# Will this change to a Trainium2 kernel pass its check?

The kernel runs 3 model parts in a row (wan, longf, mobilellm) on the 8 cores of one Trainium2 chip. It is written with Tile and Bass and kept as a source tree under src/, which a build step joins into one file. The check builds it, runs it in the instruction-level simulator with the race detector on, and compares the outputs with a reference. The source before the change passes.

## The change

~~~diff
--- a/src/common/exchange.py
+++ b/src/common/exchange.py
@@ -29,7 +29,7 @@
 class Net:
     def __init__(self, tc):
         self.tc, self.nc, self.open, self.shared = tc, tc.nc, {}, {}
-        self.lines, self.turn, self.pairs = 0, 0, [[], []]
+        self.lines, self.turn, self.pairs, self.owed = 0, 0, [[], []], []
     def _peer(self, arm, rank, to, n):
         p = get_cc_xor_peer_info(arm.logical, rank ^ to, node_id_4=arm.node_id_4)
         return dict(pid=p.peer_pid, routing_id=p.peer_routing_id, dma_engine_mask=_mask(p.peer_dma_mask, n))
@@ -70,7 +70,10 @@
             engine.clobber_nop([engine.lower_ap(d if _is_ap(d) else d[:]) for d in t.dsts])
             engine.nop().then_inc(here, 1)
         t.dsts = []
+    def owe(self, name):
+        self.owed.append(name)
     def retire(self, engine, *names):
+        names, self.owed = [*self.owed, *names], []
         ts = [self.open.pop(name) for name in names]
         srcs, gone = [s for t in ts for s in t.srcs], self.local(f"gone_{engine.engine.name}")
         with self.tc.tile_critical(done={(gone, 1): srcs}):
--- a/src/common/order.py
+++ b/src/common/order.py
@@ -12,9 +12,11 @@
         for _ in range(n or 0):
             next(stage, None)
 def pipeline(n, *steps):
-    for i in range(n + max(skew for skew, _ in steps)):
-        for skew, work in steps:
-            if 0 <= i - skew < n:
-                work(i - skew)
+    for i in range(n + max(step[0] for step in steps if step)):
+        for step in steps:
+            if step is None:
+                yield
+            elif 0 <= i - step[0] < n:
+                step[1](i - step[0])
         yield
 
--- a/src/common/residual.py
+++ b/src/common/residual.py
@@ -9,10 +9,9 @@
         net.land(t, ctx.nc.vector)
         add(c, part, recv)
     for c in range(chunks + 1 + lag):
-        ps = product(c) if c < chunks else None
         if late is not None:
             send(c - 1, late)
-        late = ps
+        late = product(c) if c < chunks else None
         if c > lag:
             join(c - lag - 1)
         if c == chunks + lag:
--- a/src/common/softmax.py
+++ b/src/common/softmax.py
@@ -15,12 +15,14 @@
     nc = ctx.nc
     nc.vector.reciprocal(st[:, 3:4], st[:, 2:3])
     nc.vector.tensor_scalar(p, p, st[:, 3:4], None, op0=ALU.mult)
-def flip(ctx, ring, p, blocks, out, copy):
+def transposes(ctx, ring, p, blocks):
     nc, m, n = ctx.nc, p.shape[0], blocks[0][1]
     ps = ctx.banks.take(ring, (128, len(blocks), m), BF16)
     for b, (a, _) in enumerate(blocks):
         nc.tensor.transpose(ps[:n, b, :], p[:, a:a + n], ctx.consts.ident[:m, :m])
-    copy(out, ps[:n, :, :])
+    return ps[:n, :, :]
+def flip(ctx, ring, p, blocks, out, copy):
+    copy(out, transposes(ctx, ring, p, blocks))
 def masked_scores(ctx, ps, q, keys, mask):
     nc, m = ctx.nc, ps.shape[0]
     for k, at, n in keys:
--- a/src/wan/attention.py
+++ b/src/wan/attention.py
@@ -1,13 +1,13 @@
 from src.common.matmul import accumulate
 from src.common.order import pipeline
-from src.common.softmax import divide, exponents, flip
+from src.common.softmax import divide, exponents, transposes
 from src.common.types import F32
 from src.common.vectors import wide
 from src.wan.config import HEADS, T
 S, TR, AV = (4, 6), (3,), (2,)
 def attend(ctx, keys, values, mix):
     nc, a, vec = ctx.nc, ctx.arena, ctx.vecs["wan"]
-    q, rq, ps, p, pT, st, out = a["qT"], a["rq"], {}, {}, {}, {}, {}
+    q, rq, ps, p, flipped, pT, st, out = a["qT"], a["rq"], {}, {}, {}, {}, {}, {}
     def scores(u):
         t, i = divmod(u, HEADS)
         ps[u] = ctx.banks.take(S, (128, 1024), F32)
@@ -19,8 +19,10 @@
         exponents(ctx, ps[u][:], p[u][:], st[u], rq[:, t:t + 1])
     def turn(u):
         divide(ctx, p[u][:], st[u])
+        flipped[u] = transposes(ctx, TR, p[u][:], [(128 * b, 128) for b in range(8)])
+    def copy(u):
         pT[u] = a.next("pT")
-        flip(ctx, TR, p[u][:], [(128 * b, 128) for b in range(8)], pT[u][:], nc.vector.tensor_copy if u % 3 == 2 else nc.scalar.copy)
+        (nc.vector.tensor_copy if u % 3 == 2 else nc.scalar.copy)(pT[u][:], flipped[u])
     def sums(u):
         t, i = divmod(u, HEADS)
         g, j = divmod(i, 4)
@@ -32,5 +34,5 @@
         if i in (3, 5):
             g, n = i // 4, i % 4 + 1
             nc.vector.tensor_add(mix[t][:, 4 * g:4 * g + n, :], out[g][:, 0:n, :], wide(vec.col("b_v", 4 * g, n), 128))
-    yield from pipeline(2 * HEADS, (0, scores), (1, weights), (2, turn), (4, keep), (3, sums))
+    yield from pipeline(2 * HEADS, (4, keep), (3, copy), (0, scores), (1, weights), (3, sums), None, (2, turn))
 
--- a/src/wan/layer.py
+++ b/src/wan/layer.py
@@ -26,8 +26,6 @@
     for t in range(2):
         ln1.residual(ctx, t, res[t])
         yield
-    start.source_products(ctx)
-    yield
 def keys(ctx, fetch_more):
     a, nc, vec = ctx.arena, ctx.nc, ctx.vecs["early"]
     sq, sums = a.next("sq"), []
@@ -40,10 +38,8 @@
     t = proj.post_key_sums(ctx, "kstat", sq, "kstat", "kstat_in")
     ctx.stream.hold(ctx.net, t)
     ctx.stream.ahead(2)
-    start.memory_rows(ctx)
+    start.more_vectors(ctx)
     start.source_vectors(ctx)
-    ctx.stream.ahead(3)
-    start.more_vectors(ctx)
     fetch_more()
     yield
     rk = a.next("rk")
@@ -71,14 +67,18 @@
     yield
 def source_positions(ctx):
     yield from start.memory(ctx)
+    start.source_products(ctx)
+    yield
     yield from source.project(ctx)
     ctx.source_sent = source.send(ctx)
+    yield
 def before_out(ctx):
     yield from mod.land(ctx, 24, ctx.nc.tensor)
     mod.biases(ctx)
     yield
+def source_norm(ctx):
     yield from source.finish(ctx, ctx.source_sent)
-    ctx.net.retire(ctx.nc.vector, "source")
+    ctx.net.owe("source")
     yield
 def run(ctx, clear_first, fetch_more, prepare, half_done):
     a, net, nc = ctx.arena, ctx.net, ctx.nc
@@ -88,27 +88,28 @@
     k, v, small = keys(ctx, fetch_more), values(ctx, clear_first), after_keys(ctx, res)
     play((k, 1), (small, 1), (k, HEADS + 1), (small, 1), (v, 2), (k, None), (v, None), (small, 1), (queries(ctx), None), (small, None))
     ctx.stream.hold(net, ctx.arrivals[-1])
-    drain(mod.own_part(ctx, ["w_mod_b.0", "w_mod_b.1"]), source_positions(ctx))
     ctx.vecs["wan"].turn(TURN)
     proj.query_scale(ctx, "q", ctx.q_sums, a["qstat"], a["qstat_in"], a["rq"])
-    pieces = before_out(ctx)
+    own, pieces, gate, keep = mod.own_part(ctx, ["w_mod_b.0", "w_mod_b.1"]), source_positions(ctx), before_out(ctx), source_norm(ctx)
     for t in ctx.arrivals[:3]:
         net.land(t, nc.tensor)
     k_tiles = [a["k_own"], *ctx.k_in]
     v_rows = [v[:, t, :] for v in (a["v_own"], *ctx.v_in) for t in range(2)]
     mix, xb, cq, stat, stat_in, rc = ([a.next(n) for _ in range(2)] for n in ("mixT", "x1", "cqT", "cstat", "cstat_in", "rc"))
     look = attention.attend(ctx, k_tiles, v_rows, mix)
-    out = [reduce.attention_out(ctx, t, "w_o", mix[t], xb[t], "in_o", half_res=res[t], scale=2, bias_row=0) for t in range(2)]
+    out = [reduce.attention_out(ctx, t, (0, 1), "w_o", mix[t], xb[t], "in_o", half_res=res[t], scale=2, bias_row=0) for t in range(2)]
     query = [cross.queries(ctx, t, xb[t], cq[t], stat[t], stat_in[t]) for t in range(2)]
-    play((look, 3))
+    play((look, 6))
     for t in ctx.arrivals[3:]:
         net.land(t, nc.tensor)
-    play((look, 1), (pieces, 1), (look, 1), (pieces, 1), (look, 1), (pieces, 1), (look, 3), (pieces, 1), (look, 1), (pieces, None), (out[0], 1), (look, 1), (out[0], 1), (look, 1), (out[0], 1), (look, 1), (out[0], 1), (look, 1),
-         (out[0], 1), (look, 1), (out[0], 1), (look, None), (out[0], 1), (query[0], 1))
+    for beside in ([], [(own, 2)], [(own, None), (pieces, 1)], [(pieces, 1)], [(pieces, 2)], [(pieces, 3)], [(pieces, 2)], [(gate, 1), (pieces, 1)],
+                   [(gate, None), (pieces, None)], [(out[0], 1)], [(out[0], 1), (keep, 1)], [(out[0], 1), (keep, 1)], [(out[0], 1), (keep, None)]):
+        play((look, 1), *beside, (look, 1))
+    play((out[0], None), (query[0], 1))
     net.retire(nc.tensor, "k_near", "k_far", "k_hop", "v_near", "v_far", "v_hop")
     mix2, xb2 = [a.next("mixT") for _ in range(2)], [a.next("x2") for _ in range(2)]
     seek = [cross.attend(ctx, t, cq[t], stat[t], stat_in[t], rc[t], mix2[t]) for t in range(2)]
-    out2 = [reduce.attention_out(ctx, t, "w_co", mix2[t], xb2[t], "in_co", res=xb[t], bias_row=2) for t in range(2)]
+    out2 = [reduce.attention_out(ctx, t, (0, 1), "w_co", mix2[t], xb2[t], "in_co", res=xb[t], bias_row=2) for t in range(2)]
     h2 = [a.next("h2T") for _ in range(2)]
     norm = [ffn.norm(ctx, xb2[t], h2[t]) for t in range(2)]
     play((query[0], 1), (out[1], 1), (query[0], 2), (out[1], 1), (query[0], 1), (out[1], 1), (seek[0], 1), (out[1], 1), (seek[0], 3),
--- a/src/wan/mod.py
+++ b/src/wan/mod.py
@@ -35,13 +35,13 @@
 def land(ctx, at, engine):
     nc, a, (n, rows, t) = ctx.nc, ctx.arena, ctx.mod_sent
     ctx.net.land(t, engine)
-    ps = ctx.banks.take((0,), (128, RANKS * n), F32)
+    ps = ctx.banks.take((3,), (128, RANKS * n), F32)
     nc.tensor.transpose(ps[:], rows[0:RANKS * n], ctx.consts.exact[:RANKS * n, :RANKS * n])
     yield
     nc.vector.tensor_add(a["mods"][:, at:at + RANKS * n], ps[:], ctx.vecs["b_mod"].col("b_mod", at, RANKS * n))
     i = 0 if at == 0 else 1
     nc.vector.tensor_scalar(a["mod_plus"][:, i, :], mod(ctx, 3 * i + 1, 0, KT), 1.0, None, op0=ALU.add)
-    ctx.net.retire(nc.vector, f"mod{n}")
+    ctx.net.owe(f"mod{n}")
     yield
 def biases(ctx):
     nc, a, vec = ctx.nc, ctx.arena, ctx.vecs["wan"]
--- a/src/wan/plan.py
+++ b/src/wan/plan.py
@@ -11,17 +11,17 @@
         Buf("b_vrows", (72, 128), BF16, s, s), Buf("b_vcols", (128, 72), F32, s, "w_att"),
         Buf("e_vrows", (24, 128), BF16, s, "w_mod"), Buf("e_vcols", (128, 24), F32, s, "w_q"),
         Buf("w_vrows", (96, 128), BF16, s, "w_mem"), Buf("w_vcols", (128, 96), F32, s, "w_down"),
-        Buf("s_vrows", (8, 128), BF16, s, "w_mem"), Buf("s_vcols", (128, 8), F32, s, "w_mem"),
-        Buf("bg", (128, 12), F32, s, "w_q"), Buf("gg", (128, 2), F32, s, "w_mem"), Buf("bg_source", (128, 2), F32, s, "w_mem"),
+        Buf("s_vrows", (8, 128), BF16, s, "w_att"), Buf("s_vcols", (128, 8), F32, s, "w_att"),
+        Buf("bg", (128, 12), F32, s, "w_q"), Buf("gg", (128, 2), F32, s, "w_att"), Buf("bg_source", (128, 2), F32, s, "w_att"),
         Buf("mod_own", (128, 6), F32, s, "w_att", copies=2), Buf("mod_rows", (6, 128), F32, s, "w_att", copies=2),
         Buf("mods_rows", (48, 128), F32, s, "w_att", copies=2), Buf("mods", (128, 72), F32, s, "w_down"),
         Buf("mod_plus", (128, 2, KT), F32, s, "w_up"), Buf("mod_bias", (128, 3, KT), F32, s, "w_down"),
         *(Buf(f"x_rows{t}", (128, 1536), BF16, s, "w_q") for t in range(2)), Buf("hello", (1, 8), F32, s, "m_out", copies=2), Buf("n_rows", (128, 2, 1536), BF16, s, "w_mod"),
         Buf("bn", (128, 2, 3, 6), F32, s, s), Buf("mv", (128, 2, 2), F32, s, s),
         Buf("nT", (128, 2, KT, 128), BF16, s, "w_mod"),
-        Buf("mem_rows", (128, 2, 1536), BF16, s, "w_mem"), Buf("memT", (128, KT, MEM), BF16, "w_q", "w_mem"),
+        Buf("memT", (128, KT, MEM), BF16, "w_att", "w_att"),
         Buf("ck_part", (128, 2, MEM), BF16, "w_mem", "w_att"), Buf("cv_part", (128, 2, 192), BF16, "w_mem", "w_att"),
-        Buf("ck_sq", (128, 2, MEM), BF16, "w_mem", "w_mem"), Buf("ck_sum", (1, MEM), F32, "w_mem", "w_att"), Buf("ck_sums", (8, MEM), F32, s, "w_att"),
+        Buf("ck_sq", (128, 2, MEM), BF16, "w_att", "w_att"), Buf("ck_sum", (1, MEM), F32, "w_mem", "w_att"), Buf("ck_sums", (8, MEM), F32, s, "w_att"),
         Buf("x0h", (128, KT, 128), BF16, s, "w_cross", copies=2), Buf("x2h", (128, 2, KT, 128), BF16, "w_up", "l_in"),
         Buf("hT", (128, 2, KT, 128), BF16, "w_mod", "w_q"),
         Buf("cs_rows", (128, 2, 2, 64), BF16, s, "w_kv"), Buf("cs_twice", (128, 2, 2, 128), BF16, s, "w_kv"),
@@ -44,7 +44,7 @@
         Buf("in_o", (128, 4, 128), BF16, "w_q", "w_cross", copies=6),
         Buf("in_co", (128, 4, 128), BF16, "w_att", "w_up", copies=6),
         Buf("in_down", (128, 4, 128), BF16, "w_ln2", "l_qkv", copies=6),
-        Buf("cqT", (128, 6, 128), BF16, "w_att", "w_ln2", copies=2), Buf("csq", (128, 6, 128), BF16, "w_att", "w_cross", copies=1),
+        Buf("cqT", (128, 6, 128), BF16, "w_cross", "w_ln2", copies=2), Buf("csq", (128, 6, 128), BF16, "w_cross", "w_cross", copies=1),
         Buf("cstat", (128, 1), F32, s, "w_down", copies=2), Buf("cstat_in", (128, 1), F32, s, "w_down", copies=2),
         Buf("rc", (128, 1), F32, s, "w_down", copies=2),
         Buf("mean", (128, 128), F32, "w_ln2", "w_up", copies=2), Buf("rstd", (128, 128), F32, "w_ln2", "w_up", copies=2),
@@ -64,6 +64,7 @@
     for c in range(2):
         at = bass.ds(rank * 768 + 3072 + 384 * c, 384)
         out.append(Load(f"w_mod_b.{c}", ((0, 128, (12, 384)), None, tall(ins["wan_w_mod"], at))))
+    out.append(Load("w_mem", ((0, 128, (2, 1536)), None, ins["wan_mem"].rearrange("(t p) d -> p t d", p=128))))
     out.append(Load("w_ckv", ((0, 128, (12, 192)), None, tall(ins["wan_w_ck"], slice(0, 192))),
                     ((12 * 192, 128, (12, 192)), None, tall(ins["wan_w_cv"], slice(0, 192)))))
     for w in ("w_o", "w_cq", "w_co"):
--- a/src/wan/proj.py
+++ b/src/wan/proj.py
@@ -41,7 +41,7 @@
     nc, a = ctx.nc, ctx.arena
     ctx.net.land(t, nc.vector)
     nc.vector.tensor_add(out[:], a[stat][:], a[stat_in][:])
-    ctx.net.retire(nc.vector, name)
+    ctx.net.owe(name)
     rsqrt(ctx, out[:], out[:], D, EPS)
 def row_sums(ctx, ring, name, sq, stat, stat_in, tokens):
     nc = ctx.nc
@@ -54,7 +54,7 @@
     nc = ctx.nc
     ctx.net.land(t, nc.vector)
     nc.vector.tensor_add(out[:], stat[:], stat_in[:])
-    ctx.net.retire(nc.vector, name)
+    ctx.net.owe(name)
     rsqrt(ctx, out[:], out[:], D, EPS, factor=SCALE)
 def values(ctx, weight, src, out):
     nc = ctx.nc
--- a/src/wan/reduce.py
+++ b/src/wan/reduce.py
@@ -2,11 +2,10 @@
 from src.common.residual import share_and_add
 from src.common.types import ACT, F32
 from src.wan.mod import mod
-ACC = (0, 1)
-def attention_out(ctx, t, weight, mix, xb, recv, half_res=None, res=None, scale=None, bias_row=0):
+def attention_out(ctx, t, ring, weight, mix, xb, recv, half_res=None, res=None, scale=None, bias_row=0):
     nc, bias = ctx.nc, ctx.arena["mod_bias"]
     def product(c):
-        ps = ctx.banks.take(ACC, (128, 4, 128), F32)
+        ps = ctx.banks.take(ring, (128, 4, 128), F32)
         for j in range(4):
             m = 4 * c + j
             w, at = ctx.stream.get(f"{weight}.{m // 6}", shape=(6, 768)), 128 * (m % 6)
--- a/src/wan/source.py
+++ b/src/wan/source.py
@@ -3,26 +3,40 @@
 from src.common.norms import rsqrt
 from src.common.types import ACT, F32
 from src.wan.config import D, EPS, KT, MEM
-ACC = (0, 1, 2, 3)
+ACC = (0, 1)
 COLS = 192
 def project(ctx):
     nc, a, vec = ctx.nc, ctx.arena, ctx.vecs["source"]
     mem, ck, cv, sq = a["memT"], a["ck_part"], a["cv_part"], a["ck_sq"]
     wk, wv = ctx.stream.get("w_ckv", shape=(12, COLS)), ctx.stream.get("w_ckv", 12 * COLS, shape=(12, COLS))
-    for j, n in enumerate((128, 64)):
+    sizes = (128, 64)
+    def key_product(j, n):
         ps = ctx.banks.take(ACC, (128, MEM), F32)
         accumulate(nc, ps[:n], [(wk[:, k, 128 * j:128 * j + n], mem[:, k, :]) for k in range(KT)])
+        return ps
+    def keep_keys(j, n, ps):
         nc.scalar.activation(ck[:n, j, :], ps[:n], ACT.Identity, bias=a["bg_source"][:n, j:j + 1], scale=a["gg"][:n, j:j + 1])
         nc.scalar.activation(sq[:n, j, :], ps[:n], ACT.Square, bias=vec.col("b_ck", j)[:n])
-        yield
-    ps = ctx.banks.take(ACC, (1, MEM), F32)
-    accumulate(nc, ps[:], [(ctx.consts.ones[:n, 0:1], sq[:n, j, :]) for j, n in enumerate((128, 64))])
-    nc.vector.tensor_copy(a["ck_sum"][:], ps[:])
-    for t in range(2):
+    def value_product(t):
         ps = ctx.banks.take(ACC, (128, COLS), F32)
         accumulate(nc, ps[:], [(mem[:, k, 128 * t:128 * t + 128], wv[:, k, :]) for k in range(KT)])
-        nc.scalar.copy(cv[:, t, :], ps[:])
-        yield
+        return ps
+    ps = key_product(0, 128)
+    yield
+    keep_keys(0, 128, ps)
+    ps = key_product(1, 64)
+    yield
+    keep_keys(1, 64, ps)
+    ps = value_product(0)
+    yield
+    nc.scalar.copy(cv[:, 0, :], ps[:])
+    ps = value_product(1)
+    yield
+    nc.scalar.copy(cv[:, 1, :], ps[:])
+    ps = ctx.banks.take(ACC, (1, MEM), F32)
+    accumulate(nc, ps[:], [(ctx.consts.ones[:n, 0:1], sq[:n, j, :]) for j, n in enumerate(sizes)])
+    yield
+    nc.vector.tensor_copy(a["ck_sum"][:], ps[:])
 def send(ctx):
     a = ctx.arena
     ck, cv, sums = a["ck"], a["cv"], a["ck_sums"]
--- a/src/wan/start.py
+++ b/src/wan/start.py
@@ -1,12 +1,13 @@
 from src.common.fetch import fetch
+from src.common.softmax import transposes
 from src.common.transpose import rows_to_cols
 from src.common.vectors import Vectors
 from src.wan.config import KT
-RING = (4, 5, 6, 7)
+RING, BESIDE = (4, 5, 6, 7), (0, 1)
 def tokens(ctx):
     for t in range(2):
         x = ctx.arena[f"x_rows{t}"]
-        fetch(ctx, ctx.nc.sync, f"x{t}", [(x[:], ctx.ins["wan_x"][128 * t:128 * t + 128, :])], [x])
+        fetch(ctx, ctx.nc.scalar, f"x{t}", [(x[:], ctx.ins["wan_x"][128 * t:128 * t + 128, :])], [x])
 def inputs(ctx):
     nc, a, ins = ctx.nc, ctx.arena, ctx.ins
     fetch(ctx, nc.scalar, "cond", [(a["cond_rows"][:], ins["wan_cond"].rearrange("o (t p) -> (o t) p", p=128))], [a["cond_rows"]])
@@ -26,7 +27,7 @@
     ctx.nc.vector.tensor_mul(ctx.arena["bg"][:, 0:12], v.col("b_q", 0, 12), v.col("g_qn", 0, 12))
 def source_products(ctx):
     nc, a, v = ctx.nc, ctx.arena, ctx.vecs["source"]
-    v.turn(RING)
+    v.turn(BESIDE)
     nc.vector.tensor_mul(a["gg"][:], v.col("g_ckn", 0, 2), v.col("g_cqn", 0, 2))
     nc.vector.tensor_mul(a["bg_source"][:], v.col("b_ck", 0, 2), a["gg"][:])
 def rotary(ctx):
@@ -39,13 +40,14 @@
         out = a[("cosT", "sinT")[i]]
         for t in range(2):
             rows_to_cols(ctx, RING, twice[:, i, t, :], 1, lambda k0, n, ps: nc.vector.tensor_copy(out[:, 128 * t:128 * t + 128], ps[:, 0, :]))
-def memory_rows(ctx):
-    rows = ctx.arena["mem_rows"]
-    fetch(ctx, ctx.nc.sync, "mem", [(rows[:], ctx.ins["wan_mem"].rearrange("(t p) d -> p t d", p=128))], [rows])
 def memory(ctx):
-    nc, a = ctx.nc, ctx.arena
-    for t in range(2):
-        cols = a["memT"][:, :, 128 * t:128 * t + 128]
-        rows_to_cols(ctx, RING, a["mem_rows"][:, t], KT, lambda k0, n, ps: nc.scalar.copy(cols[:, k0:k0 + n, :], ps[:, :, :]), 6)
+    nc, rows, late = ctx.nc, ctx.stream.get("w_mem", shape=(2, 1536)), None
+    for u in range(5):
+        if late:
+            nc.scalar.copy(*late)
+        if u < 4:
+            t, part = divmod(u, 2)
+            cols = ctx.arena["memT"][:, 6 * part:6 * part + 6, 128 * t:128 * t + 128]
+            late = cols, transposes(ctx, BESIDE, rows[:, t, 768 * part:768 * part + 768], [(128 * k, 128) for k in range(6)])
         yield
 
~~~

## Review

The change moves source projection into the attention loop, defers retires through owe, and reassigns buffers in plan.py. Which buffers carry the marks w_att, w_mem, w_cross and w_q?

~~~text
$ cat -n src/wan/plan.py | sed -n '1,80p'
1	from concourse import bass
2	from src.common.arena import Buf
3	from src.common.stream import Load, tall
4	from src.common.types import BF16, F32
5	from src.wan.config import FF_OWN, KT, MEM, T, UP_TILES
6	STAGES = ["w_start", "w_mod", "w_kv", "w_q", "w_mem", "w_att", "w_cross", "w_ln2", "w_up", "w_down", "w_out"]
7	def bufs():
8	    s = "w_start"
9	    return [
10	        Buf("cond_rows", (12, 128), BF16, s, s), Buf("condT", (128, 12), BF16, s, "w_att"),
11	        Buf("b_vrows", (72, 128), BF16, s, s), Buf("b_vcols", (128, 72), F32, s, "w_att"),
12	        Buf("e_vrows", (24, 128), BF16, s, "w_mod"), Buf("e_vcols", (128, 24), F32, s, "w_q"),
13	        Buf("w_vrows", (96, 128), BF16, s, "w_mem"), Buf("w_vcols", (128, 96), F32, s, "w_down"),
14	        Buf("s_vrows", (8, 128), BF16, s, "w_mem"), Buf("s_vcols", (128, 8), F32, s, "w_mem"),
15	        Buf("bg", (128, 12), F32, s, "w_q"), Buf("gg", (128, 2), F32, s, "w_mem"), Buf("bg_source", (128, 2), F32, s, "w_mem"),
16	        Buf("mod_own", (128, 6), F32, s, "w_att", copies=2), Buf("mod_rows", (6, 128), F32, s, "w_att", copies=2),
17	        Buf("mods_rows", (48, 128), F32, s, "w_att", copies=2), Buf("mods", (128, 72), F32, s, "w_down"),
18	        Buf("mod_plus", (128, 2, KT), F32, s, "w_up"), Buf("mod_bias", (128, 3, KT), F32, s, "w_down"),
19	        *(Buf(f"x_rows{t}", (128, 1536), BF16, s, "w_q") for t in range(2)), Buf("hello", (1, 8), F32, s, "m_out", copies=2), Buf("n_rows", (128, 2, 1536), BF16, s, "w_mod"),
20	        Buf("bn", (128, 2, 3, 6), F32, s, s), Buf("mv", (128, 2, 2), F32, s, s),
21	        Buf("nT", (128, 2, KT, 128), BF16, s, "w_mod"),
22	        Buf("mem_rows", (128, 2, 1536), BF16, s, "w_mem"), Buf("memT", (128, KT, MEM), BF16, "w_q", "w_mem"),
23	        Buf("ck_part", (128, 2, MEM), BF16, "w_mem", "w_att"), Buf("cv_part", (128, 2, 192), BF16, "w_mem", "w_att"),
24	        Buf("ck_sq", (128, 2, MEM), BF16, "w_mem", "w_mem"), Buf("ck_sum", (1, MEM), F32, "w_mem", "w_att"), Buf("ck_sums", (8, MEM), F32, s, "w_att"),
25	        Buf("x0h", (128, KT, 128), BF16, s, "w_cross", copies=2), Buf("x2h", (128, 2, KT, 128), BF16, "w_up", "l_in"),
26	        Buf("hT", (128, 2, KT, 128), BF16, "w_mod", "w_q"),
27	        Buf("cs_rows", (128, 2, 2, 64), BF16, s, "w_kv"), Buf("cs_twice", (128, 2, 2, 128), BF16, s, "w_kv"),
28	        Buf("cosT", (128, T), F32, s, "w_q"), Buf("sinT", (128, T), F32, s, "w_q"),
29	        Buf("xg", (128, 2, T), BF16, "w_kv", "w_q", copies=3), Buf("sq", (128, 6, T), BF16, "w_kv", "w_q"),
30	        Buf("t1", (128, 2, T), F32, "w_kv", "w_q", copies=2), Buf("t3", (128, 2, T), F32, "w_kv", "w_kv", copies=3),
31	        Buf("kstat", (128, T), F32, "w_kv", "w_q"), Buf("kstat_in", (128, T), F32, s, "w_kv"),
32	        Buf("rk", (128, T), F32, "w_kv", "w_att", copies=2),
33	        Buf("qstat", (128, 2), F32, s, "w_down"), Buf("qstat_in", (128, 2), F32, s, "w_down"), Buf("rq", (128, 2), F32, s, "w_down"),
34	        Buf("ck", (128, 6, MEM), BF16, s, "w_ln2"), Buf("cv", (128, 2, 768), BF16, s, "w_ln2"),
35	        Buf("k_own", (128, 6, T), BF16, "w_kv", "w_att"), Buf("k_in", (128, 6, T), BF16, s, "w_att", copies=3),
36	        Buf("v_own", (128, 2, 768), BF16, "w_kv", "w_att"), Buf("v_in", (128, 2, 768), BF16, s, "w_att", copies=3),
37	        Buf("qT", (128, 6, T), BF16, "w_q", "w_att"),
38	        Buf("p", (128, 1024), BF16, "w_att", "w_ln2", copies=3),
39	        Buf("pT", (128, 8, 128), BF16, "w_att", "w_ln2", copies=2),
40	        Buf("st", (128, 8), F32, s, "w_down", copies=6),
41	        Buf("mixT", (128, 6, 128), BF16, "w_att", "w_up", copies=2),
42	        Buf("x1", (128, KT, 128), BF16, "w_att", "w_ln2", copies=2), Buf("x2", (128, KT, 128), BF16, "w_cross", "w_up", copies=2),
43	        Buf("part", (128, 4, 128), BF16, "w_att", "l_qkv", copies=6),
44	        Buf("in_o", (128, 4, 128), BF16, "w_q", "w_cross", copies=6),
45	        Buf("in_co", (128, 4, 128), BF16, "w_att", "w_up", copies=6),
46	        Buf("in_down", (128, 4, 128), BF16, "w_ln2", "l_qkv", copies=6),
47	        Buf("cqT", (128, 6, 128), BF16, "w_att", "w_ln2", copies=2), Buf("csq", (128, 6, 128), BF16, "w_att", "w_cross", copies=1),
48	        Buf("cstat", (128, 1), F32, s, "w_down", copies=2), Buf("cstat_in", (128, 1), F32, s, "w_down", copies=2),
49	        Buf("rc", (128, 1), F32, s, "w_down", copies=2),
50	        Buf("mean", (128, 128), F32, "w_ln2", "w_up", copies=2), Buf("rstd", (128, 128), F32, "w_ln2", "w_up", copies=2),
51	        Buf("sq2", (128, KT, 128), BF16, "w_ln2", "w_up"),
52	        Buf("h2T", (128, KT, 128), BF16, "w_ln2", "w_up", copies=2),
53	        Buf("hid", (128, UP_TILES, T), BF16, "w_up", "w_down"),
54	        Buf("x3T", (128, KT, T), BF16, "w_down", "l_qkv"), Buf("x3b", (128, 8, 6, 32), BF16, "w_down", "l_att"),
55	        Buf("y_rows", (128, 2, 1536), BF16, "w_out", "m_out"),
56	    ]
57	def loads(ins, rank):
58	    out = [Load("w_mod_a", ((0, 128, (12, 384)), None, tall(ins["wan_w_mod"], bass.ds(rank * 384, 384))))]
59	    def tall12(w, c, n=384):
60	        out.append(Load(f"{w}.{c}", ((0, 128, (12, n)), None, tall(ins["wan_" + w], slice(384 * c, 384 * c + n)))))
61	    for w in ("w_k", "w_v", "w_q"):
62	        for c in range(2):
63	            tall12(w, c)
64	    for c in range(2):
65	        at = bass.ds(rank * 768 + 3072 + 384 * c, 384)
66	        out.append(Load(f"w_mod_b.{c}", ((0, 128, (12, 384)), None, tall(ins["wan_w_mod"], at))))
67	    out.append(Load("w_ckv", ((0, 128, (12, 192)), None, tall(ins["wan_w_ck"], slice(0, 192))),
68	                    ((12 * 192, 128, (12, 192)), None, tall(ins["wan_w_cv"], slice(0, 192)))))
69	    for w in ("w_o", "w_cq", "w_co"):
70	        for c in range(2):
71	            if w == "w_cq":
72	                tall12(w, c)
73	            else:
74	                out.append(Load(f"{w}.{c}", ((0, 128, (6, 768)), None, tall(ins["wan_" + w], slice(768 * c, 768 * c + 768)))))
75	    for c in range(6):
76	        tall12("w_up", c, min(384, FF_OWN - 384 * c))
77	    down = ins["wan_w_down"]
78	    for c in range(6):
79	        cols = slice(256 * c, 256 * c + 256)
80	        out.append(Load(f"w_down.{c}", ((0, 128, (17, 256)), None, tall(down[0:17 * 128, :], cols)),
~~~

plan.py takes Buf from src/common/arena.py. How does the arena place a buffer between its begin and end marks?

~~~text
$ cat -n src/common/arena.py | sed -n '1,69p'
1	from dataclasses import dataclass
2	from concourse import mybir
3	BANK = 2048
4	LIMIT = 212_800
5	@dataclass(frozen=True)
6	class Buf:
7	    name: str
8	    shape: tuple
9	    dtype: object
10	    first: str
11	    last: str
12	    copies: int = 1
13	    @property
14	    def slot_bytes(self):
15	        n = 1
16	        for d in self.shape[1:]:
17	            n *= d
18	        return -(-n * mybir.dt.size(self.dtype) // 32) * 32
19	    @property
20	    def bytes(self):
21	        return self.slot_bytes * self.copies
22	def place(bufs, stages):
23	    at = {s: i for i, s in enumerate(stages)}
24	    span = {b.name: (at[b.first], at[b.last]) for b in bufs}
25	    long = lambda b: 1 + span[b.name][1] - span[b.name][0]
26	    for key in (lambda b: -b.bytes * long(b), lambda b: -b.bytes * long(b) ** 2, lambda b: -b.bytes * long(b) ** 0.5,
27	                lambda b: (-long(b), -b.bytes), lambda b: -b.bytes, lambda b: (span[b.name][0], -b.bytes)):
28	        placed, lost = _lowest(sorted(bufs, key=key), span)
29	        if not lost:
30	            return placed
31	    raise AssertionError(f"SBUF plan: no room for {lost}")
32	def _lowest(bufs, span):
33	    placed = {}
34	    for b in bufs:
35	        lo, hi = span[b.name]
36	        assert lo <= hi, b.name
37	        taken = sorted((placed[o.name], placed[o.name] + o.bytes) for o in bufs
38	                       if o.name in placed and span[o.name][0] <= hi and lo <= span[o.name][1])
39	        off = 0
40	        for a, z in taken:
41	            if off + b.bytes <= a:
42	                break
43	            off = max(off, z)
44	        if off + b.bytes > LIMIT:
45	            return placed, b.name
46	        placed[b.name] = off
47	    return placed, None
48	class Arena:
49	    def __init__(self, pool, bufs, stages):
50	        self.pool, self.bufs = pool, {b.name: b for b in bufs}
51	        assert len(self.bufs) == len(bufs), "two buffers of one name"
52	        self.offsets, self.made, self.turn = place(bufs, stages), {}, {}
53	    def __getitem__(self, name):
54	        if name not in self.made:
55	            self.made[name] = self.next(name)
56	        return self.made[name]
57	    def next(self, name):
58	        b = self.bufs[name]
59	        turn = self.turn[name] = self.turn.get(name, -1) + 1
60	        off = self.offsets[name] + b.slot_bytes * (turn % b.copies)
61	        return self.pool.tile(list(b.shape), b.dtype, name=f"{name}_{turn}", offset=off)
62	class Banks:
63	    def __init__(self, pool):
64	        self.pool, self.turn, self.count = pool, {}, 0
65	    def take(self, ring, shape, dtype):
66	        turn = self.turn[ring] = self.turn.get(ring, -1) + 1
67	        self.count += 1
68	        bank = ring[turn % len(ring)]
69	        return self.pool.tile(list(shape), dtype, name=f"ps{self.count}", offset=bank * BANK)
~~~

Three things are in view. One: s_vrows, memT, ck_sq, cqT and csq change spans, and place() reuses bytes by span. Two: banks 0, 1 and 3 may be shared between attention and source. Three: owe() leaves entries unreleased. How does run() order these pieces?

~~~text
$ cat -n src/wan/layer.py | sed -n '72,126p'
72	def source_positions(ctx):
73	    yield from start.memory(ctx)
74	    yield from source.project(ctx)
75	    ctx.source_sent = source.send(ctx)
76	def before_out(ctx):
77	    yield from mod.land(ctx, 24, ctx.nc.tensor)
78	    mod.biases(ctx)
79	    yield
80	    yield from source.finish(ctx, ctx.source_sent)
81	    ctx.net.retire(ctx.nc.vector, "source")
82	    yield
83	def run(ctx, clear_first, fetch_more, prepare, half_done):
84	    a, net, nc = ctx.arena, ctx.net, ctx.nc
85	    ctx.k_in, ctx.v_in, ctx.sums = [a.next("k_in") for _ in range(3)], [a.next("v_in") for _ in range(3)], {}
86	    res = [a.next("x0h") for _ in range(2)]
87	    begin(ctx)
88	    k, v, small = keys(ctx, fetch_more), values(ctx, clear_first), after_keys(ctx, res)
89	    play((k, 1), (small, 1), (k, HEADS + 1), (small, 1), (v, 2), (k, None), (v, None), (small, 1), (queries(ctx), None), (small, None))
90	    ctx.stream.hold(net, ctx.arrivals[-1])
91	    drain(mod.own_part(ctx, ["w_mod_b.0", "w_mod_b.1"]), source_positions(ctx))
92	    ctx.vecs["wan"].turn(TURN)
93	    proj.query_scale(ctx, "q", ctx.q_sums, a["qstat"], a["qstat_in"], a["rq"])
94	    pieces = before_out(ctx)
95	    for t in ctx.arrivals[:3]:
96	        net.land(t, nc.tensor)
97	    k_tiles = [a["k_own"], *ctx.k_in]
98	    v_rows = [v[:, t, :] for v in (a["v_own"], *ctx.v_in) for t in range(2)]
99	    mix, xb, cq, stat, stat_in, rc = ([a.next(n) for _ in range(2)] for n in ("mixT", "x1", "cqT", "cstat", "cstat_in", "rc"))
100	    look = attention.attend(ctx, k_tiles, v_rows, mix)
101	    out = [reduce.attention_out(ctx, t, "w_o", mix[t], xb[t], "in_o", half_res=res[t], scale=2, bias_row=0) for t in range(2)]
102	    query = [cross.queries(ctx, t, xb[t], cq[t], stat[t], stat_in[t]) for t in range(2)]
103	    play((look, 3))
104	    for t in ctx.arrivals[3:]:
105	        net.land(t, nc.tensor)
106	    play((look, 1), (pieces, 1), (look, 1), (pieces, 1), (look, 1), (pieces, 1), (look, 3), (pieces, 1), (look, 1), (pieces, None), (out[0], 1), (look, 1), (out[0], 1), (look, 1), (out[0], 1), (look, 1), (out[0], 1), (look, 1),
107	         (out[0], 1), (look, 1), (out[0], 1), (look, None), (out[0], 1), (query[0], 1))
108	    net.retire(nc.tensor, "k_near", "k_far", "k_hop", "v_near", "v_far", "v_hop")
109	    mix2, xb2 = [a.next("mixT") for _ in range(2)], [a.next("x2") for _ in range(2)]
110	    seek = [cross.attend(ctx, t, cq[t], stat[t], stat_in[t], rc[t], mix2[t]) for t in range(2)]
111	    out2 = [reduce.attention_out(ctx, t, "w_co", mix2[t], xb2[t], "in_co", res=xb[t], bias_row=2) for t in range(2)]
112	    h2 = [a.next("h2T") for _ in range(2)]
113	    norm = [ffn.norm(ctx, xb2[t], h2[t]) for t in range(2)]
114	    play((query[0], 1), (out[1], 1), (query[0], 2), (out[1], 1), (query[0], 1), (out[1], 1), (seek[0], 1), (out[1], 1), (seek[0], 3),
115	         (out[1], 1), (seek[0], 1), (out[1], 1), (seek[0], 1), (out[1], 1), (query[1], 1), (seek[0], 1), (query[1], 2), (seek[0], None),
116	         (out2[0], 1), (query[1], 1), (out2[0], 1), (query[1], 1), (out2[0], 1), (seek[1], 1), (out2[0], 1),
117	         (seek[1], 3), (out2[0], 1), (seek[1], 1), (out2[0], 1), (seek[1], 1), (out2[0], 1), (norm[0], 1), (seek[1], 1), (norm[0], 1),
118	         (seek[1], None), (out2[1], 1), (norm[0], 2), (out2[1], 1), (norm[0], 1), (out2[1], 1), (norm[0], 1), (out2[1], 1),
119	         (norm[0], 1))
120	    up = [ffn.up(ctx, t, h2[t]) for t in range(2)]
121	    play((up[0], 1), (out2[1], 2), (up[0], 1), (out2[1], 1), (norm[1], 1), (up[0], 1), (norm[1], 3),
122	         (up[0], 1), (norm[1], None), (up[0], None), (up[1], 1), (ffn.halve(ctx, 0, xb2[0]), None), (prepare, 1),
123	         (up[1], 1), (ffn.halve(ctx, 1, xb2[1]), None), (prepare, None), (up[1], None))
124	    down = ffn.down(ctx, half_done)
125	    play((down, 6))
126	    return down
~~~

The pipeline of src/wan/attention.py is reordered by the change. Which banks do S, TR and AV name, and which bank turn does each step take before the change?

~~~text
$ cat -n src/wan/attention.py | sed -n '1,35p'
1	from src.common.matmul import accumulate
2	from src.common.order import pipeline
3	from src.common.softmax import divide, exponents, flip
4	from src.common.types import F32
5	from src.common.vectors import wide
6	from src.wan.config import HEADS, T
7	S, TR, AV = (4, 6), (3,), (2,)
8	def attend(ctx, keys, values, mix):
9	    nc, a, vec = ctx.nc, ctx.arena, ctx.vecs["wan"]
10	    q, rq, ps, p, pT, st, out = a["qT"], a["rq"], {}, {}, {}, {}, {}
11	    def scores(u):
12	        t, i = divmod(u, HEADS)
13	        ps[u] = ctx.banks.take(S, (128, 1024), F32)
14	        for b, k in enumerate(keys):
15	            nc.tensor.matmul(ps[u][:, T * b:T * b + T], q[:, i, 128 * t:128 * t + 128], k[:, i, :], start=True, stop=True)
16	    def weights(u):
17	        t = u // HEADS
18	        p[u], st[u] = a.next("p"), a.next("st")
19	        exponents(ctx, ps[u][:], p[u][:], st[u], rq[:, t:t + 1])
20	    def turn(u):
21	        divide(ctx, p[u][:], st[u])
22	        pT[u] = a.next("pT")
23	        flip(ctx, TR, p[u][:], [(128 * b, 128) for b in range(8)], pT[u][:], nc.vector.tensor_copy if u % 3 == 2 else nc.scalar.copy)
24	    def sums(u):
25	        t, i = divmod(u, HEADS)
26	        g, j = divmod(i, 4)
27	        if j == 0:
28	            out[g] = ctx.banks.take(AV, (128, 4, 128), F32)
29	        accumulate(nc, out[g][:, j, :], [(v[:, 128 * i:128 * i + 128], pT[u][:, b, :]) for b, v in enumerate(values)])
30	    def keep(u):
31	        t, i = divmod(u, HEADS)
32	        if i in (3, 5):
33	            g, n = i // 4, i % 4 + 1
34	            nc.vector.tensor_add(mix[t][:, 4 * g:4 * g + n, :], out[g][:, 0:n, :], wide(vec.col("b_v", 4 * g, n), 128))
35	    yield from pipeline(2 * HEADS, (0, scores), (1, weights), (2, turn), (4, keep), (3, sums))
~~~

The change puts a yield between each product and its readers in project of src/wan/source.py. Which buffers and banks do send and finish use?

~~~text
$ cat -n src/wan/source.py | sed -n '1,52p'
1	from src.common.exchange import RANKS, Send
2	from src.common.matmul import accumulate
3	from src.common.norms import rsqrt
4	from src.common.types import ACT, F32
5	from src.wan.config import D, EPS, KT, MEM
6	ACC = (0, 1, 2, 3)
7	COLS = 192
8	def project(ctx):
9	    nc, a, vec = ctx.nc, ctx.arena, ctx.vecs["source"]
10	    mem, ck, cv, sq = a["memT"], a["ck_part"], a["cv_part"], a["ck_sq"]
11	    wk, wv = ctx.stream.get("w_ckv", shape=(12, COLS)), ctx.stream.get("w_ckv", 12 * COLS, shape=(12, COLS))
12	    for j, n in enumerate((128, 64)):
13	        ps = ctx.banks.take(ACC, (128, MEM), F32)
14	        accumulate(nc, ps[:n], [(wk[:, k, 128 * j:128 * j + n], mem[:, k, :]) for k in range(KT)])
15	        nc.scalar.activation(ck[:n, j, :], ps[:n], ACT.Identity, bias=a["bg_source"][:n, j:j + 1], scale=a["gg"][:n, j:j + 1])
16	        nc.scalar.activation(sq[:n, j, :], ps[:n], ACT.Square, bias=vec.col("b_ck", j)[:n])
17	        yield
18	    ps = ctx.banks.take(ACC, (1, MEM), F32)
19	    accumulate(nc, ps[:], [(ctx.consts.ones[:n, 0:1], sq[:n, j, :]) for j, n in enumerate((128, 64))])
20	    nc.vector.tensor_copy(a["ck_sum"][:], ps[:])
21	    for t in range(2):
22	        ps = ctx.banks.take(ACC, (128, COLS), F32)
23	        accumulate(nc, ps[:], [(mem[:, k, 128 * t:128 * t + 128], wv[:, k, :]) for k in range(KT)])
24	        nc.scalar.copy(cv[:, t, :], ps[:])
25	        yield
26	def send(ctx):
27	    a = ctx.arena
28	    ck, cv, sums = a["ck"], a["cv"], a["ck_sums"]
29	    def table(r):
30	        side, block = divmod(r, 4)
31	        out = [Send(q, sums[r:r + 1, :], a["ck_sum"][:], 1) for q in range(RANKS)]
32	        for g in range(4):
33	            to = 2 * g + side
34	            for j in range(3):
35	                head, half = divmod(3 * block + j, 2)
36	                rows = slice(64 * (j % 2), 64 * (j % 2) + 64)
37	                out.append(Send(to, ck[64 * half:64 * half + 64, head, :], a["ck_part"][rows, j // 2, :], 4))
38	            out += [Send(to, cv[:, t, COLS * block:COLS * block + COLS], a["cv_part"][:, t, :], 8) for t in range(2)]
39	        return out
40	    return ctx.net.post("source", table, [ck, cv, sums], [a["ck_part"], a["cv_part"], a["ck_sum"]])
41	def finish(ctx, sent):
42	    nc, a = ctx.nc, ctx.arena
43	    ctx.net.land(sent, nc.vector)
44	    ps = ctx.banks.take((3,), (128, MEM), F32)
45	    nc.tensor.matmul(ps[:], ctx.consts.exact_ones[:RANKS, :], a["ck_sums"][:], start=True, stop=True)
46	    rk = a.next("rk")
47	    rsqrt(ctx, rk[:], ps[:], D, EPS)
48	    yield
49	    for j in range(3):
50	        rows = a["ck"][:, 2 * j:2 * j + 2, :]
51	        nc.vector.tensor_mul(rows, rows, rk[:].unsqueeze(1).broadcast_to([128, 2, MEM]))
52	        yield
~~~

In src/wan/mod.py, own_part and land would run inside the attention. Which banks, names and stream slots do own_part, land and biases use?

~~~text
$ cat -n src/wan/mod.py | sed -n '1,53p'
1	from src.common.matmul import accumulate
2	from src.common.tables import SILU
3	from src.common.types import ACT, ALU, BF16, F32
4	from src.common.exchange import RANKS, Send
5	from src.wan.config import KT
6	RING = (4, 5, 6, 7)
7	def condition(ctx):
8	    nc, a = ctx.nc, ctx.arena
9	    ps = ctx.banks.take(RING, (128, 12), BF16)
10	    nc.tensor.transpose(ps[:], a["cond_rows"][:], ctx.consts.ident[:12, :12])
11	    nc.vector.tensor_copy(a["condT"][:], ps[:])
12	    ctx.vecs["b_mod"].turn(RING)
13	def activate(ctx):
14	    rows = ctx.arena["cond_rows"]
15	    ctx.tables.use(SILU)
16	    ctx.nc.scalar.activation(rows[:], rows[:], ACT.Silu)
17	def own_part(ctx, slots):
18	    nc, a, n = ctx.nc, ctx.arena, 3 * len(slots)
19	    cond, ps, own, rows = a["condT"], ctx.banks.take((0,), (128, n), F32), a.next("mod_own"), a.next("mod_rows")
20	    for c, slot in enumerate(slots):
21	        w = ctx.stream.get(slot, shape=(12, 384))
22	        for j in range(3):
23	            accumulate(nc, ps[:, 3 * c + j:3 * c + j + 1],
24	                       [(w[:, k, 128 * j:128 * j + 128], cond[:, k:k + 1]) for k in range(KT)])
25	    yield
26	    nc.vector.tensor_copy(own[:, 0:n], ps[:])
27	    yield
28	    ps = ctx.banks.take((0,), (n, 128), F32)
29	    nc.tensor.transpose(ps[:], own[:, 0:n], ctx.consts.exact[:])
30	    yield
31	    nc.vector.tensor_copy(rows[0:n], ps[:])
32	    dst = a.next("mods_rows")
33	    ctx.mod_sent = n, dst, ctx.net.post(f"mod{n}", lambda r: [Send(q, dst[n * r:n * r + n, :], rows[0:n], 8) for q in range(RANKS)], [dst], [rows])
34	    yield
35	def land(ctx, at, engine):
36	    nc, a, (n, rows, t) = ctx.nc, ctx.arena, ctx.mod_sent
37	    ctx.net.land(t, engine)
38	    ps = ctx.banks.take((0,), (128, RANKS * n), F32)
39	    nc.tensor.transpose(ps[:], rows[0:RANKS * n], ctx.consts.exact[:RANKS * n, :RANKS * n])
40	    yield
41	    nc.vector.tensor_add(a["mods"][:, at:at + RANKS * n], ps[:], ctx.vecs["b_mod"].col("b_mod", at, RANKS * n))
42	    i = 0 if at == 0 else 1
43	    nc.vector.tensor_scalar(a["mod_plus"][:, i, :], mod(ctx, 3 * i + 1, 0, KT), 1.0, None, op0=ALU.add)
44	    ctx.net.retire(nc.vector, f"mod{n}")
45	    yield
46	def biases(ctx):
47	    nc, a, vec = ctx.nc, ctx.arena, ctx.vecs["wan"]
48	    for i, (k, b) in enumerate(((2, "b_o"), (5, "b_down"))):
49	        nc.vector.scalar_tensor_tensor(a["mod_bias"][:, i, :], mod(ctx, k, 0, KT), 0.5, vec.col(b, 0, KT), op0=ALU.mult, op1=ALU.mult)
50	    nc.vector.tensor_scalar(a["mod_bias"][:, 2, :], vec.col("b_co", 0, KT), 0.5, None, op0=ALU.mult)
51	def mod(ctx, i, k=0, n=1):
52	    a = 12 * i + k
53	    return ctx.arena["mods"][:, a:a + n]
~~~

mod.py lines 38 to 41 showed a bank taken and transposed into, one yield, then a Vector read; the change puts it in bank 3, the ring of the attention transposes, and pieces run between two halves. owe also keeps kstat open beyond its span. Where do the docs describe release, overlap and manual order for a tile allocated over a live one?

~~~text
$ grep -rnE 'overlap|releas|manual_schedule|offset=|deadlock' docs
(library or docs, not printed)
~~~

layer.py lines 103 to 107 play stages by counts through src/common/order.py, whose body is only partly shown by the change. How does play treat a count, and how a count of None?

~~~text
$ cat -n src/common/order.py | sed -n '1,19p'
1	def drain(*stages):
2	    for s in stages:
3	        for _ in s:
4	            pass
5	def chain(*stages):
6	    for s in stages:
7	        yield from s
8	def play(*steps):
9	    for stage, n in steps:
10	        if n is None:
11	            drain(stage)
12	        for _ in range(n or 0):
13	            next(stage, None)
14	def pipeline(n, *steps):
15	    for i in range(n + max(skew for skew, _ in steps)):
16	        for skew, work in steps:
17	            if 0 <= i - skew < n:
18	                work(i - skew)
19	        yield
~~~

order.py lines 8 to 13 showed that play runs next once per count and drains on None. The docs grep pointed to docs/trainium-docs/programming-models/02-tile.md, line 48, on tiles with offsets; what manual order does was not shown in it. Which lines of that file describe manual_schedule and the release of a tile that a later instruction still reads?

~~~text
$ grep -rnE 'manual_schedule|[Rr]elease|last use|deadlock|[Oo]verwritten|earlier tile' docs/trainium-docs/programming-models/02-tile.md
(library or docs, not printed)
~~~

02-tile.md line 48 showed that, where tiles are placed with offset=, the first write of one waits for the last use of those written earlier on its bytes; line 184 showed that inside a manual_schedule region the listed engines, or all of them if none is listed, keep the written order. The deferred release of kstat and of the other owed names depends on the next retire. Which lines in the whole of src call retire?

~~~text
$ grep -rnE 'retire\(' src
src/wan/proj.py:44:    ctx.net.retire(nc.vector, name)
src/wan/proj.py:57:    ctx.net.retire(nc.vector, name)
src/wan/layer.py:81:    ctx.net.retire(ctx.nc.vector, "source")
src/wan/layer.py:108:    net.retire(nc.tensor, "k_near", "k_far", "k_hop", "v_near", "v_far", "v_hop")
src/wan/mod.py:44:    ctx.net.retire(nc.vector, f"mod{n}")
src/mobilellm/layer.py:45:    net.retire(nc.tensor, "m_in", "m_rows")
src/mobilellm/layer.py:47:    net.retire(nc.tensor, "m_kv")
src/schedule.py:52:    ctx.net.retire(nc.sync, *list(ctx.net.open))
src/common/exchange.py:73:    def retire(self, engine, *names):
src/common/residual.py:19:            net.retire(ctx.nc.vector, *(f"{name}.{i}" for i in range(chunks)))
src/longf/layer.py:28:    net.retire(nc.tensor, "l_in", "l_k", "l_v")
src/longf/sublayer.py:26:    net.retire(nc.vector, name)
~~~

out[0] is advanced by single counts in the change and share_and_add is rewritten to take its product after the send. What does src/common/residual.py read before the change?

~~~text
$ cat -n src/common/residual.py | sed -n '1,20p'
1	def share_and_add(ctx, name, part_buf, recv_buf, chunks, product, finish, add, lag=3):
2	    net, lines, sent, late = ctx.net, ctx.net.pair_lines(chunks), [], None
3	    def send(c, ps):
4	        part, recv = ctx.arena.next(part_buf), ctx.arena.next(recv_buf)
5	        finish(c, part, ps)
6	        sent.append((part, recv, net.swap(f"{name}.{c}", recv, part, lines[c])))
7	    def join(c):
8	        part, recv, t = sent[c]
9	        net.land(t, ctx.nc.vector)
10	        add(c, part, recv)
11	    for c in range(chunks + 1 + lag):
12	        ps = product(c) if c < chunks else None
13	        if late is not None:
14	            send(c - 1, late)
15	        late = ps
16	        if c > lag:
17	            join(c - lag - 1)
18	        if c == chunks + lag:
19	            net.retire(ctx.nc.vector, *(f"{name}.{i}" for i in range(chunks)))
20	        yield
~~~

residual.py line 19 retires on Vector at the end of each share_and_add, so the names owed by then would wait until out[0] drains. The unit numbers of the bank 3 hazard depend on the count of heads, which no printed line gave. Which value has HEADS in src/wan/config.py?

~~~text
$ cat -n src/wan/config.py | sed -n '1,22p'
1	NAME = "wan"
2	D, T, MEM = 1536, 256, 256
3	KT = D // 128
4	HEADS, HD = 6, 128
5	OWN = HEADS * HD
6	FF, FF_OWN = 4480, 2240
7	UP_TILES = 18
8	EPS = 1e-6
9	SCALE = 0.088388348
10	KEYS = 1024
11	CHUNK = 3
12	SIDE, GROUP, ALL = "hbm", ("core_a", "core_b"), ("core_a", "core_b", "hbm")
13	def specs():
14	    out = {"wan_x": (GROUP, None), "wan_cos": (GROUP, None), "wan_sin": (GROUP, None)}
15	    for n in ("q", "k", "v", "cq"):
16	        out[f"wan_w_{n}"], out[f"wan_b_{n}"] = (None, SIDE), (SIDE,)
17	    out["wan_w_ck"] = out["wan_w_cv"] = (None, ALL)
18	    out["wan_b_ck"] = out["wan_g_ckn"] = out["wan_g_cqn"] = (ALL,)
19	    out["wan_b_cv"] = out["wan_g_qn"] = out["wan_g_kn"] = (SIDE,)
20	    out["wan_w_o"] = out["wan_w_co"] = out["wan_w_down"] = (SIDE, None)
21	    out["wan_w_up"], out["wan_b_up"] = (None, SIDE), (SIDE,)
22	    return out
~~~

The config file gave HEADS 6 in Wan, so attention has 12 units. Does the check of the changed kernel end in the cycle that the Vector order and bank 3 form?

## Verdict

1. The change moves mod.land's PSUM tile from bank 0 to bank 3, the bank of attention's TR ring; it runs between attention's steps, as before.
2. Before, banks (0,) and (3,) kept the two apart. By 02-tile.md line 48, the first write to a tile placed with offset= is held back until the last use of earlier-written tiles that share its bytes; by line 184, a manual_schedule region keeps the written order on the engines it lists, or on all if it lists none.
3. An attention iteration now has two halves; from iteration 4 on, side work stands between them. play((look, 6)) covers iterations 0 to 2. The list entry with index 7, (gate, 1), stands in iteration 10: mod.py lines 38-40 take bank 3, transpose on Tensor and yield, unread.
4. The second half then runs turn(8): its transposes take bank 3 and must wait for the land tile's reader, the Vector tensor_add of line 41, written only at (gate, None) in iteration 11.
5. The first half of iteration 11 runs copy(8); 8 % 3 == 2 selects Vector. So Vector holds copy(8), which needs the transposes, ahead of the tensor_add that they need: a closed cycle.
6. source.finish reads bank 3 before its yield, so it opens no such window.
7. Open: kstat ends at w_q but is now retired when out[0] drains (residual.py line 19); its offset was not worked out, and an overlap would likely be another cycle. The placement of memT and ck_sq was not worked through either.
8. The bank 3 cycle weighs most: deadlock.

Forecast: deadlock.

## The check

~~~text
tile_stack_wan_longf_mobilellm.py: 49 modules, 1986 lines
E   concourse.bass_interp.DeadlockException: Deadlock detected!
E   Tile ps78_6062 (needed by I-6063, InstMatmult from src/common/softmax.py:22) is waiting for a slot of tag 'offset=6144 bytes=2048 bufs=1 align_bytes=32' of pool 'banks' (bufs=1); all of that tag's slots are held by ps76_6044.
E   If the tiles on a line above must be live at the same time, raise bufs= for their tag or give some of them another tag.
E   If tiles on the same bytes must be live at the same time, give one of them other bytes, for example with offset= or a larger ring window.
Core 0 deadlocked waiting for tile slot ps78_6062 (space=PSUM, bytes=262144, tag=Some("offset=6144 bytes=2048 bufs=1 align_bytes=32_banks_98")) in I-6063
(cores stuck: [0]; every core's waits and its program are in check.log)
1 failed
~~~

## Finding the cause

The check named the tile ps78_6062, needed by a transpose from softmax.py line 22, as waiting at offset 6144, which is 3 times BANK 2048, for ps76_6044. The message does not name the maker of ps76_6044. Which lines of check.log name ps76 or the instruction that still has to read it?

~~~text
$ grep -rnE 'ps76_6044|ps7[5-9]_|I-604[0-9]|I-605[0-9]|I-606[0-9]|mod\.py|order\.py' check.log
2:Core 0, ins I-6064, InstMatmult from src/common/softmax.py:22 deadlocked waiting for instruction I-6063, InstMatmult from src/common/softmax.py:22 to start in instruction I-6064
3:Core 0, ins I-6065, InstMatmult from src/common/softmax.py:22 deadlocked waiting for instruction I-6064, InstMatmult from src/common/softmax.py:22 to start in instruction I-6065
4:Core 0, ins I-6065, InstMatmult from src/common/softmax.py:22 deadlocked waiting for instruction I-6063, InstMatmult from src/common/softmax.py:22 to start in instruction I-6065
5:Core 0, ins I-6066, InstMatmult from src/common/softmax.py:22 deadlocked waiting for instruction I-6063, InstMatmult from src/common/softmax.py:22 to start in instruction I-6066
6:Core 0, ins I-6066, InstMatmult from src/common/softmax.py:22 deadlocked waiting for instruction I-6065, InstMatmult from src/common/softmax.py:22 to start in instruction I-6066
7:Core 0, ins I-6066, InstMatmult from src/common/softmax.py:22 deadlocked waiting for instruction I-6064, InstMatmult from src/common/softmax.py:22 to start in instruction I-6066
8:Core 0, ins I-6067, InstMatmult from src/common/softmax.py:22 deadlocked waiting for instruction I-6063, InstMatmult from src/common/softmax.py:22 to start in instruction I-6067
9:Core 0, ins I-6067, InstMatmult from src/common/softmax.py:22 deadlocked waiting for instruction I-6065, InstMatmult from src/common/softmax.py:22 to start in instruction I-6067
10:Core 0, ins I-6067, InstMatmult from src/common/softmax.py:22 deadlocked waiting for instruction I-6064, InstMatmult from src/common/softmax.py:22 to start in instruction I-6067
11:Core 0, ins I-6067, InstMatmult from src/common/softmax.py:22 deadlocked waiting for instruction I-6066, InstMatmult from src/common/softmax.py:22 to start in instruction I-6067
12:Core 0, ins I-6068, InstMatmult from src/common/softmax.py:22 deadlocked waiting for instruction I-6063, InstMatmult from src/common/softmax.py:22 to start in instruction I-6068
13:Core 0, ins I-6068, InstMatmult from src/common/softmax.py:22 deadlocked waiting for instruction I-6067, InstMatmult from src/common/softmax.py:22 to start in instruction I-6068
14:Core 0, ins I-6068, InstMatmult from src/common/softmax.py:22 deadlocked waiting for instruction I-6065, InstMatmult from src/common/softmax.py:22 to start in instruction I-6068
15:Core 0, ins I-6068, InstMatmult from src/common/softmax.py:22 deadlocked waiting for instruction I-6064, InstMatmult from src/common/softmax.py:22 to start in instruction I-6068
16:Core 0, ins I-6068, InstMatmult from src/common/softmax.py:22 deadlocked waiting for instruction I-6066, InstMatmult from src/common/softmax.py:22 to start in instruction I-6068
17:Core 0, ins I-6069, InstMatmult from src/common/softmax.py:22 deadlocked waiting for instruction I-6068, InstMatmult from src/common/softmax.py:22 to start in instruction I-6069
[cut]
~~~

The message left the maker of ps76_6044 open; src/ now holds the changed kernel. Which counts for gate and pieces stand in the loop of src/wan/layer.py, and which line could take both gate steps before the second look?

~~~text
$ cat -n src/wan/layer.py | sed -n '66,110p'
66	    ctx.arrivals = [*ctx.net.forward(ctx.k_sent), *ctx.net.forward(ctx.v_sent)]
67	    yield
68	def source_positions(ctx):
69	    yield from start.memory(ctx)
70	    start.source_products(ctx)
71	    yield
72	    yield from source.project(ctx)
73	    ctx.source_sent = source.send(ctx)
74	    yield
75	def before_out(ctx):
76	    yield from mod.land(ctx, 24, ctx.nc.tensor)
77	    mod.biases(ctx)
78	    yield
79	def source_norm(ctx):
80	    yield from source.finish(ctx, ctx.source_sent)
81	    ctx.net.owe("source")
82	    yield
83	def run(ctx, clear_first, fetch_more, prepare, half_done):
84	    a, net, nc = ctx.arena, ctx.net, ctx.nc
85	    ctx.k_in, ctx.v_in, ctx.sums = [a.next("k_in") for _ in range(3)], [a.next("v_in") for _ in range(3)], {}
86	    res = [a.next("x0h") for _ in range(2)]
87	    begin(ctx)
88	    k, v, small = keys(ctx, fetch_more), values(ctx, clear_first), after_keys(ctx, res)
89	    play((k, 1), (small, 1), (k, HEADS + 1), (small, 1), (v, 2), (k, None), (v, None), (small, 1), (queries(ctx), None), (small, None))
90	    ctx.stream.hold(net, ctx.arrivals[-1])
91	    ctx.vecs["wan"].turn(TURN)
92	    proj.query_scale(ctx, "q", ctx.q_sums, a["qstat"], a["qstat_in"], a["rq"])
93	    own, pieces, gate, keep = mod.own_part(ctx, ["w_mod_b.0", "w_mod_b.1"]), source_positions(ctx), before_out(ctx), source_norm(ctx)
94	    for t in ctx.arrivals[:3]:
95	        net.land(t, nc.tensor)
96	    k_tiles = [a["k_own"], *ctx.k_in]
97	    v_rows = [v[:, t, :] for v in (a["v_own"], *ctx.v_in) for t in range(2)]
98	    mix, xb, cq, stat, stat_in, rc = ([a.next(n) for _ in range(2)] for n in ("mixT", "x1", "cqT", "cstat", "cstat_in", "rc"))
99	    look = attention.attend(ctx, k_tiles, v_rows, mix)
100	    out = [reduce.attention_out(ctx, t, (0, 1), "w_o", mix[t], xb[t], "in_o", half_res=res[t], scale=2, bias_row=0) for t in range(2)]
101	    query = [cross.queries(ctx, t, xb[t], cq[t], stat[t], stat_in[t]) for t in range(2)]
102	    play((look, 6))
103	    for t in ctx.arrivals[3:]:
104	        net.land(t, nc.tensor)
105	    for beside in ([], [(own, 2)], [(own, None), (pieces, 1)], [(pieces, 1)], [(pieces, 2)], [(pieces, 3)], [(pieces, 2)], [(gate, 1), (pieces, 1)],
106	                   [(gate, None), (pieces, None)], [(out[0], 1)], [(out[0], 1), (keep, 1)], [(out[0], 1), (keep, 1)], [(out[0], 1), (keep, None)]):
107	        play((look, 1), *beside, (look, 1))
108	    play((out[0], None), (query[0], 1))
109	    net.retire(nc.tensor, "k_near", "k_far", "k_hop", "v_near", "v_far", "v_hop")
110	    mix2, xb2 = [a.next("mixT") for _ in range(2)], [a.next("x2") for _ in range(2)]
~~~

The layer lines show the loop, but the yields of mod.land decide what one gate step covers. Where do the take in bank 3, the yield and the Vector read stand in the changed src/wan/mod.py?

~~~text
$ cat -n src/wan/mod.py | sed -n '34,51p'
34	    yield
35	def land(ctx, at, engine):
36	    nc, a, (n, rows, t) = ctx.nc, ctx.arena, ctx.mod_sent
37	    ctx.net.land(t, engine)
38	    ps = ctx.banks.take((3,), (128, RANKS * n), F32)
39	    nc.tensor.transpose(ps[:], rows[0:RANKS * n], ctx.consts.exact[:RANKS * n, :RANKS * n])
40	    yield
41	    nc.vector.tensor_add(a["mods"][:, at:at + RANKS * n], ps[:], ctx.vecs["b_mod"].col("b_mod", at, RANKS * n))
42	    i = 0 if at == 0 else 1
43	    nc.vector.tensor_scalar(a["mod_plus"][:, i, :], mod(ctx, 3 * i + 1, 0, KT), 1.0, None, op0=ALU.add)
44	    ctx.net.owe(f"mod{n}")
45	    yield
46	def biases(ctx):
47	    nc, a, vec = ctx.nc, ctx.arena, ctx.vecs["wan"]
48	    for i, (k, b) in enumerate(((2, "b_o"), (5, "b_down"))):
49	        nc.vector.scalar_tensor_tensor(a["mod_bias"][:, i, :], mod(ctx, k, 0, KT), 0.5, vec.col(b, 0, KT), op0=ALU.mult, op1=ALU.mult)
50	    nc.vector.tensor_scalar(a["mod_bias"][:, 2, :], vec.col("b_co", 0, KT), 0.5, None, op0=ALU.mult)
51	def mod(ctx, i, k=0, n=1):
~~~

check.log showed the Vector copy I-6072 at attention.py line 25 waiting on transposes, I-6063 to I-6069 among them, and I-6091 at mod.py line 41 waiting behind softmax.py line 11. Do further lines name tile slots, such as SBUF bytes held by kstat?

~~~text
$ grep -rnE 'slot|held by|kstat|pool '"'"'sbuf|Copy from|mod\.py:4[0-9]' check.log
1:INFO:   [tile-sched] seeded slot tags at schedule_block entry: 249
30:Core 0, ins I-6072, InstTensorCopy from src/wan/attention.py:25 deadlocked waiting for instruction I-6068, InstMatmult from src/common/softmax.py:22 to complete in instruction I-6072
31:Core 0, ins I-6072, InstTensorCopy from src/wan/attention.py:25 deadlocked waiting for instruction I-6065, InstMatmult from src/common/softmax.py:22 to complete in instruction I-6072
32:Core 0, ins I-6072, InstTensorCopy from src/wan/attention.py:25 deadlocked waiting for instruction I-6069, InstMatmult from src/common/softmax.py:22 to complete in instruction I-6072
33:Core 0, ins I-6072, InstTensorCopy from src/wan/attention.py:25 deadlocked waiting for instruction I-6066, InstMatmult from src/common/softmax.py:22 to complete in instruction I-6072
34:Core 0, ins I-6072, InstTensorCopy from src/wan/attention.py:25 deadlocked waiting for instruction I-6070, InstMatmult from src/common/softmax.py:22 to complete in instruction I-6072
35:Core 0, ins I-6072, InstTensorCopy from src/wan/attention.py:25 deadlocked waiting for instruction I-6063, InstMatmult from src/common/softmax.py:22 to complete in instruction I-6072
36:Core 0, ins I-6072, InstTensorCopy from src/wan/attention.py:25 deadlocked waiting for instruction I-6067, InstMatmult from src/common/softmax.py:22 to complete in instruction I-6072
37:Core 0, ins I-6072, InstTensorCopy from src/wan/attention.py:25 deadlocked waiting for instruction I-6064, InstMatmult from src/common/softmax.py:22 to complete in instruction I-6072
45:Core 0, ins I-6080, InstTensorReduce from src/common/softmax.py:6 deadlocked waiting for instruction I-6072, InstTensorCopy from src/wan/attention.py:25 to start in instruction I-6080
49:Core 0, ins I-6083, InstMatmult from src/common/matmul.py:4 deadlocked waiting for instruction I-6072, InstTensorCopy from src/wan/attention.py:25 to complete in instruction I-6083
51:Core 0, ins I-6084, InstMatmult from src/common/matmul.py:4 deadlocked waiting for instruction I-6072, InstTensorCopy from src/wan/attention.py:25 to complete in instruction I-6084
53:Core 0, ins I-6085, InstMatmult from src/common/matmul.py:4 deadlocked waiting for instruction I-6072, InstTensorCopy from src/wan/attention.py:25 to complete in instruction I-6085
55:Core 0, ins I-6086, InstMatmult from src/common/matmul.py:4 deadlocked waiting for instruction I-6072, InstTensorCopy from src/wan/attention.py:25 to complete in instruction I-6086
57:Core 0, ins I-6087, InstMatmult from src/common/matmul.py:4 deadlocked waiting for instruction I-6072, InstTensorCopy from src/wan/attention.py:25 to complete in instruction I-6087
59:Core 0, ins I-6088, InstMatmult from src/common/matmul.py:4 deadlocked waiting for instruction I-6072, InstTensorCopy from src/wan/attention.py:25 to complete in instruction I-6088
[cut]
~~~

check.log shows a chain that is likely a cycle: the transposes of softmax.py line 22 wait for the slot of ps76, the Vector copy of attention.py line 25 waits for them, and the Vector add of mod.py line 41 waits behind that copy. No SBUF slot stood among the lines printed. Does the check pass when the gate's read of bank 3 precedes the second half?

The message names ps78, the tile of the transposes of softmax.py line 22, waiting for offset 6144, bank 3, held by ps76. From the order of the takes, ps76 is likely mod.land's tile: mod.py line 38 now takes bank 3, line 39 fills it, and line 40 yields. The loop entry (gate, 1) of layer.py line 105 stops there, and the second half of iteration 10 then gives bank 3 to the transposes of unit 8. Vector's written order puts copy(8), attention.py line 25, before the read in mod.py line 41, which stands in iteration 11. Check.log shows that copy waiting for the transposes, and line 41 waiting behind it; the transposes likely wait for line 41 to free the bank. The split at (gate, 1), with land's tile in bank 3, set it off.

~~~diff
--- a/src/wan/layer.py
+++ b/src/wan/layer.py
@@ -102,7 +102,7 @@
     play((look, 6))
     for t in ctx.arrivals[3:]:
         net.land(t, nc.tensor)
-    for beside in ([], [(own, 2)], [(own, None), (pieces, 1)], [(pieces, 1)], [(pieces, 2)], [(pieces, 3)], [(pieces, 2)], [(gate, 1), (pieces, 1)],
+    for beside in ([], [(own, 2)], [(own, None), (pieces, 1)], [(pieces, 1)], [(pieces, 2)], [(pieces, 3)], [(pieces, 2)], [(gate, 2), (pieces, 1)],
                    [(gate, None), (pieces, None)], [(out[0], 1)], [(out[0], 1), (keep, 1)], [(out[0], 1), (keep, 1)], [(out[0], 1), (keep, None)]):
         play((look, 1), *beside, (look, 1))
     play((out[0], None), (query[0], 1))
~~~

The build likely orders the kernel, since the Vector add of mod.py line 41 now stands before the transposes of unit 8 take bank 3 and before copy(8). The run likely passes. One doubt left is the late retire of kstat, whose bytes were not placed by hand.

~~~text
tile_stack_wan_longf_mobilellm.py: 49 modules, 1986 lines
Relative error of output 0 in the simulator: 4.532e-03
Relative error of output 1 in the simulator: 6.809e-03
Relative error of output 2 in the simulator: 7.194e-03
1 passed
~~~

## Why

The change puts the PSUM tile of mod.land (src/wan/mod.py) in bank 3, where attention's transposes also lie. With (gate, 1) in src/wan/layer.py, land stopped between its transpose and the Vector read at mod.py line 41. That iteration's second half then took bank 3 for unit 8. Its transposes waited for ps76, likely land's tile; Vector's copy(8) waited for those transposes, and the read at line 41 stood behind that copy. Tile's scheduler reported the deadlock at the build. Changing only (gate, 1) to (gate, 2) let the check pass; no run changed the bank alone.

In these runs, the build failed with land's read written after both the next take of its bank and the Vector copy of the tile taken there; it held with the read written before that take, as in the source before the change.

Read before the verdict: src/wan/plan.py:1-80, src/common/arena.py:1-69, src/wan/layer.py:72-126, src/wan/attention.py:1-35, src/wan/source.py:1-52, src/wan/mod.py:1-53, src/common/order.py:1-19, src/common/residual.py:1-20, src/wan/config.py:1-22.
